# Will this change to a Trainium2 kernel pass its check?

The kernel runs 3 model parts in a row (nomic, lumina, bloom560) on the 8 cores of one Trainium2 chip. It is written with Tile and Bass and kept as a source tree under src/, which a build step joins into one file. The check builds it, runs it in the instruction-level simulator with the race detector on, and compares the outputs with a reference. The source before the change passes.

## The change

~~~diff
--- a/src/common/attn.py
+++ b/src/common/attn.py
@@ -74,22 +74,29 @@
         pe.wait(*ready)
         for _ in self.score_steps(0):
             warm(self.k, 5, 1)
+        self.max_rows(0)
+        scores = self.begin_scores(1)
         for i in range(n):
-            scores = self.score_steps(i + 1) if i + 1 < n else iter(())
             values = self.value_steps(i - 1) if i else iter(())
-            self.max_rows(i)
-            for _ in range(3):
-                next(scores, None)
             pe.wait(self.rows)
             for b in range(self.kt):
+                if b == self.kt - 1 and i + 1 < n:
+                    for _ in scores:
+                        pass
+                    self.max_rows(i + 1)
+                    scores = self.begin_scores(i + 2)
                 self.exp_step(i, b)
-                next(scores, None)
+                if b < self.kt - 1:
+                    next(scores, None)
                 if b % 2:
                     next(values, None)
-            for _ in scores:
-                pass
             for _ in values:
                 pass
         for _ in self.value_steps(n - 1):
             pass
+    def begin_scores(self, i):
+        scores = self.score_steps(i) if i < len(self.items) else iter(())
+        for _ in range(3):
+            next(scores, None)
+        return scores
 
--- a/src/common/exchange.py
+++ b/src/common/exchange.py
@@ -22,11 +22,11 @@
         self.transfers = GROUPS[self.group]
         self.outs = {name: self.dram[buf][:, :] if buf in self.dram else self.k.at(buf)[:] for name, (buf, _) in self.transfers.items()}
         self.cc = self.stack.enter_context(self.k.tc.collective(replica_groups=ALL, shared_outs=list(self.outs.values()), sems=len(self.outs)))
-    def send(self, name, src, first=False):
+    def send(self, name, src):
         pattern, form = self.transfers[name][1]
         out, sem = self._out_and_sem(name)
         inc = self.cc.remote_dma_broadcast_einops(out, src, remote_sem=sem, **{form: pattern})
-        self.cc.wait_inc(sem, inc, acquire=[out], block_collective=first)
+        self.cc.wait_inc(sem, inc, acquire=[out])
     def send_to_first(self, name, src, store=None):
         (out, sem), n = self._out_and_sem(name), src.shape[0]
         for arm in self.k.tc.SwitchCoreId([EngineType.Pool, EngineType.SP], n=ARMS):
--- a/src/schedule.py
+++ b/src/schedule.py
@@ -69,12 +69,11 @@
     for q in range(4):
         with section(k, f"lumina_h{q}"):
             l_oproj.quarter(k, q)
-        ex.send(f"h2_{q}", k.at(f"l_h{q}")[:].rearrange("p b j -> p (b j)"), first=q == 0)
-        if q == 0:
-            with section(k, "bloom_keys"):
-                cache.keys(k, range(8, 16), 2, act_only=True)
-                warm(k, 4, 20)
+        ex.send(f"h2_{q}", k.at(f"l_h{q}")[:].rearrange("p b j -> p (b j)"))
     ex.send("x16", k.at("b_x16")[:].rearrange("p b t -> p (b t)"))
+    with section(k, "bloom_keys"):
+        cache.keys(k, range(8, 16), 2, act_only=True)
+        warm(k, 4, 20)
 def after(n, side):
     for _ in range(n):
         yield
@@ -87,7 +86,7 @@
         l_ffn.take(k)
         l_ffn.hidden(k, 0, iter(()))
         l_ffn.down(k, 0, iter(()))
-    ex.send("b_part0", k.at("b_part0")[:].rearrange("p b t -> p (b t)"), first=True)
+    ex.send("b_part0", k.at("b_part0")[:].rearrange("p b t -> p (b t)"))
     ex.send("sum0", flat(k.at("l_part0")))
     side = after(8, b_attend.steps(k))
     with section(k, "lumina_ffn1"):
@@ -101,7 +100,7 @@
         l_ffn.down(k, 2, both(side, rows))
         for _ in both(side, rows):
             pass
-    ex.send("b_mix", k.at("b_mix")[:], first=True)
+    ex.send("b_mix", k.at("b_mix")[:])
     ex.send("sum2", flat(k.at("l_part0")))
     send_y1(k, ex, 0, [])
     with section(k, "lumina_ffn3"):
~~~

## Review

The diff reorders scores, row maxima and exponentials in src/common/attn.py and drops block_collective from src/common/exchange.py. The first hunk comes first: which tiles do score_steps, max_rows, exp_step and value_steps read and write?

~~~text
$ cat -n src/common/attn.py | sed -n '1,80p'
1	from src.common.names import EXP, MAX, MUL, X
2	from src.common.warm import warm
3	class Attention:
4	    def __init__(self, k, prefix, items, kt, finish=None):
5	        self.items, self.finish = items, finish
6	        self.nc, self.k, self.l, self.kt = k.nc, k, k, kt
7	        self.b = {n: k.at(n) for n in ("qT", "kT", "v")} | {"mix": k.at(f"{prefix}_mix")}
8	        for n in ("part", "negm", "recip", f"{prefix}_pT"):
9	            self.b[n[-2:] if n[-2:] == "pT" else n] = [k.at(f"{n}{i}") for i in range(2)]
10	        self.bank, self.free = k.bank, k.free
11	        self.s_turn = self.t_turn = 0
12	        self.maxed, self.exped, self.pt_free, self.negm_free = {}, {}, {}, {}
13	    def score_steps(self, i):
14	        h, t0, t1 = self.items[i]
15	        pe, dve = self.l.pe, self.l.dve
16	        nk = self.kt * 128
17	        part, negm = self.b["part"][i % 2], self.b["negm"][i % 2]
18	        chunks = [(c, min(512, nk - c)) for c in range(0, nk, 512)]
19	        for t in range(t0, t1):
20	            for j, (c, w) in enumerate(chunks):
21	                bank = self.s_turn % 3
22	                self.s_turn += 1
23	                pe.wait(self.free[bank])
24	                done = pe.tick(self.nc.tensor.matmul(self.bank(bank)[:, 0:w], self.b["qT"][:, h, t * 128 : t * 128 + 128], self.b["kT"][:, h, c : c + w], start=True, stop=True))
25	                dve.wait(done)
26	                self.free[bank] = dve.tick(self.nc.vector.tensor_reduce(part[:, t - t0, j : j + 1], self.bank(bank)[:, 0:w], X, MAX))
27	                yield
28	        dve.wait(dve.now, self.negm_free.get(i % 2))
29	        self.maxed[i] = dve.tick(self.nc.vector.tensor_reduce(negm[:, 0 : t1 - t0], part[:, 0 : t1 - t0, 0 : len(chunks)], X, MAX, negate=True))
30	    def max_rows(self, i):
31	        h, t0, t1 = self.items[i]
32	        pe, act = self.l.pe, self.l.act
33	        bank = 3 + self.t_turn % 3
34	        self.t_turn += 1
35	        pe.wait(self.free[bank], self.maxed[i])
36	        for t in range(t0, t1):
37	            done = pe.tick(self.nc.tensor.matmul(self.bank(bank)[64:65, (t - t0) * 128 : (t - t0) * 128 + 128], self.b["negm"][i % 2][:, t - t0 : t - t0 + 1], self.k.ident, start=True, stop=True))
38	        self.negm_free[i % 2] = done
39	        act.wait(done)
40	        self.free[bank] = self.rows = act.tick(self.nc.scalar.copy(self.b["qT"][64:65, h, t0 * 128 : t1 * 128], self.bank(bank)[64:65, 0 : (t1 - t0) * 128]))
41	    def exp_step(self, i, b):
42	        h, t0, t1 = self.items[i]
43	        pe, act = self.l.pe, self.l.act
44	        w = (t1 - t0) * 128
45	        bank = 3 + self.t_turn % 3
46	        self.t_turn += 1
47	        pe.wait(self.free[bank])
48	        done = pe.tick(self.nc.tensor.matmul(self.bank(bank)[:, 0:w], self.b["kT"][:, h, b * 128 : b * 128 + 128], self.b["qT"][:, h, t0 * 128 : t1 * 128], start=True, stop=True))
49	        act.wait(done, self.pt_free.get(i % 2) if b == 0 else None)
50	        self.exped[i] = self.free[bank] = act.tick(self.nc.scalar.activation(self.b["pT"][i % 2][:, b, 0:w], self.bank(bank)[:, 0:w], EXP, scale=0.125))
51	    def value_steps(self, i):
52	        h, t0, t1 = self.items[i]
53	        pe, dve, n = self.l.pe, self.l.dve, t1 - t0
54	        bank = 6 + i % 2
55	        out = self.bank(bank)[:, 0 : n * 65].rearrange("p (t e) -> p t e", t=n)
56	        pe.wait(self.free[bank], self.exped[i])
57	        for t in range(n):
58	            for b in range(self.kt):
59	                inst = self.nc.tensor.matmul(out[:, t, :], self.b["pT"][i % 2][:, b, t * 128 : t * 128 + 128], self.b["v"][:, b, h, :], start=b == 0, stop=b == self.kt - 1)
60	            if t == n - 1:
61	                self.pt_free[i % 2] = done = pe.tick(inst)
62	            yield
63	        recip = self.b["recip"][i % 2]
64	        dve.wait(done)
65	        got = dve.tick(self.nc.vector.reciprocal(recip[:, 0:n], out[:, :, 64]))
66	        dve.wait(got)
67	        mix = self.b["mix"][:, t0:t1, h * 64 : h * 64 + 64]
68	        self.mixed = self.free[bank] = dve.tick(self.nc.vector.tensor_tensor(mix, out[:, :, 0:64], recip[:, 0:n].unsqueeze(2).to_broadcast([128, n, 64]), MUL))
69	        if self.finish and h == self.items[-1][0]:
70	            yield
71	            self.finish(t0, t1, self.mixed)
72	    def run(self, ready):
73	        n, pe = len(self.items), self.l.pe
74	        pe.wait(*ready)
75	        for _ in self.score_steps(0):
76	            warm(self.k, 5, 1)
77	        for i in range(n):
78	            scores = self.score_steps(i + 1) if i + 1 < n else iter(())
79	            values = self.value_steps(i - 1) if i else iter(())
80	            self.max_rows(i)
~~~

Lines 13-68 show the rotation: scores use banks 0-2, row maxima and exponentials banks 3-5, values banks 6-7, each behind free, with maxed set at generator exhaustion. The schedule hunk moves bloom_keys behind the sends; what surrounds it in src/schedule.py, and which sections lie between the sends?

~~~text
$ cat -n src/schedule.py | sed -n '1,80p'
1	from src.bloom import attend as b_attend
2	from src.bloom import cache, final, setup
3	from src.bloom import ffn as b_ffn
4	from src.common import consts, heads
5	from src.common.arena import SLAB
6	from src.common.core import Core
7	from src.common.exchange import Exchange
8	from src.common.names import BF
9	from src.common.plan import loads, whole
10	from src.common.section import section
11	from src.common.warm import warm
12	from src.lumina import attend as l_attend
13	from src.lumina import ffn as l_ffn
14	from src.lumina import fold, mod, z
15	from src.lumina import inputs as l_inputs
16	from src.lumina import oproj as l_oproj
17	from src.lumina import qkv as l_qkv
18	from src.nomic import attend, ffn, inputs, oproj, output, qkv
19	def nomic(k, ex):
20	    with section(k, "nomic_qkv"):
21	        inputs.load_weights(k)
22	        inputs.load(k)
23	        k.nc.scalar.preload_act_table_set(k.EXP_LN)
24	        consts.fill(k)
25	        consts.load(k)
26	        heads.fill(k)
27	        k.stream.feed()
28	        warm(k, 7, 14)
29	        qkv.run(k)
30	        consts.table(k, 4)
31	        mod.silu(k)
32	        k.nc.scalar.preload_act_table_set(k.EXP_LN)
33	        fold.fill(k)
34	    with section(k, "nomic_attention"):
35	        attend.run(k)
36	    ex.send("n_mix", k.at("n_send")[:])
37	    with section(k, "modulation"):
38	        mod.product(k, 5)
39	    ex.send("mod", k.at("l_own")[:])
40	    with section(k, "nomic_tail"):
41	        heads.clear_max(k)
42	        warm(k, 7, 8)
43	        oproj.run(k)
44	        ffn.run(k)
45	        k.nc.scalar.preload_act_table_set(k.EXP_LN)
46	        z.run(k)
47	    ex.send("z", k.at("l_z")[:].rearrange("p b c -> p (b c)"))
48	    with section(k, "nomic_rows"):
49	        l_inputs.load(k)
50	        fold.bias(k, 6)
51	        l_inputs.tables(k)
52	        output.run(k)
53	        warm(k, 7, 22)
54	    store_own_y0(k)
55	def lumina(k, ex):
56	    with section(k, "lumina_qkv"):
57	        l_qkv.run(k)
58	    ex.send_to_first("y0", k.at("n_y0")[:].rearrange("p h c -> p (h c)"), lambda: store_y0(k, ex))
59	    ex.next_group()
60	    with section(k, "lumina_attention"):
61	        setup.load(k)
62	        setup.constants(k)
63	        cache.load(k)
64	        l_attend.run(k)
65	    ex.send("l_mix", k.at("l_mix")[:])
66	    with section(k, "lumina_oproj"):
67	        setup.run(k, 1)
68	        l_oproj.run(k)
69	    for q in range(4):
70	        with section(k, f"lumina_h{q}"):
71	            l_oproj.quarter(k, q)
72	        ex.send(f"h2_{q}", k.at(f"l_h{q}")[:].rearrange("p b j -> p (b j)"), first=q == 0)
73	        if q == 0:
74	            with section(k, "bloom_keys"):
75	                cache.keys(k, range(8, 16), 2, act_only=True)
76	                warm(k, 4, 20)
77	    ex.send("x16", k.at("b_x16")[:].rearrange("p b t -> p (b t)"))
78	def after(n, side):
79	    for _ in range(n):
80	        yield
~~~

The exchange hunk drops the argument block_collective from wait_inc in send, so its meaning decides whether sends can still be ordered or met by other increments. Which library and documentation lines define or describe block_collective and wait_inc?

~~~text
$ grep -rnE 'block_collective|def wait_inc' lib/concourse
(library or docs, not printed)
~~~

src/schedule.py lines 69-77 sent h2_0, ran bloom_keys, then h2_1 to h2_3 and x16. The grep pointed to lib/concourse/tile.py lines 727-806, where wait_inc on a collective's slot executes as a Pool instruction under block_collective and, unlike a wait for a kept semaphore, executes nothing by itself otherwise. What must hold there for an unexecuted wait, and what does its absence leave unordered?

~~~text
$ cat -n lib/concourse/tile.py | sed -n '727,806p'
(library or docs, not printed)
~~~

Lines 745-754 of lib/concourse/tile.py showed that a blocking wait on a slot holds this collective's later sends until the count, one named use being a send that takes nothing from the acquired buffers and goes to a destination its peer has only just given up; without block_collective a wait on a slot, though not on a kept semaphore, executes nothing itself. The earlier grep also pointed to lib/concourse/open_sends.py line 656. Which rule does the build enforce there, and would a send without the wait be refused?

~~~text
$ cat -n lib/concourse/open_sends.py | sed -n '600,670p'
(library or docs, not printed)
~~~

Lines 653-657 of lib/concourse/open_sends.py tie that refusal to sends counting on their own local_sem, while the printed send passes only remote_sem, so this rule does not reach it. The exchange hunk shows GROUPS mapping names to destination buffers; which destinations, groups and slots does src/common/exchange.py give?

~~~text
$ cat -n src/common/exchange.py | sed -n '1,75p'
1	from contextlib import ExitStack
2	from concourse.libnrt import PhysicalAddress, get_dma_mask_from_physical, logical_to_physical_core_id
3	from concourse.mybir import EngineType
4	CORES = 8
5	ARMS = 256
6	ALL = [list(range(CORES))]
7	GATHER, SCATTER = ("R p c -> S p R c", "repeat"), ("R p s f -> s p R f", "rearrange")
8	FIRST = ("to core 0", None)
9	GROUPS = (
10	    {"mod": ("l_mod", GATHER), "n_mix": ("n_recv", SCATTER), "z": ("l_zs", GATHER), "y0": ("y0_rows", FIRST)},
11	    {"l_mix": ("l_recv", SCATTER), "x16": ("b_x16s", GATHER), **{f"h2_{q}": (f"l_h2_{q}", GATHER) for q in range(4)},
12	     "b_part0": ("b_px", GATHER), "sum0": ("l_sum0", SCATTER), "sum1": ("l_sum1", SCATTER)},
13	    {"b_mix": ("b_every", GATHER), "b_parts": ("b_parts", GATHER), "sum2": ("l_sum2", SCATTER), "sum3": ("l_sum3", SCATTER),
14	     **{f"y1_{q}": (f"y1_rows{q}", FIRST) for q in range(4)}},
15	)
16	class Exchange:
17	    def __init__(self, k, dram):
18	        self.k, self.dram, self.stack, self.group = k, dram, ExitStack(), -1
19	    def next_group(self):
20	        self.stack.close()
21	        self.group += 1
22	        self.transfers = GROUPS[self.group]
23	        self.outs = {name: self.dram[buf][:, :] if buf in self.dram else self.k.at(buf)[:] for name, (buf, _) in self.transfers.items()}
24	        self.cc = self.stack.enter_context(self.k.tc.collective(replica_groups=ALL, shared_outs=list(self.outs.values()), sems=len(self.outs)))
25	    def send(self, name, src, first=False):
26	        pattern, form = self.transfers[name][1]
27	        out, sem = self._out_and_sem(name)
28	        inc = self.cc.remote_dma_broadcast_einops(out, src, remote_sem=sem, **{form: pattern})
29	        self.cc.wait_inc(sem, inc, acquire=[out], block_collective=first)
30	    def send_to_first(self, name, src, store=None):
31	        (out, sem), n = self._out_and_sem(name), src.shape[0]
32	        for arm in self.k.tc.SwitchCoreId([EngineType.Pool, EngineType.SP], n=ARMS):
33	            rank = arm.logical % CORES
34	            if rank == 0:
35	                self.cc.wait_inc(sem, sum(_mask(arm, r).bit_count() for r in range(1, CORES)), acquire=[out])
36	                if store:
37	                    store()
38	            else:
39	                to = _address(arm, 0)
40	                self.cc.remote_dma(out[n * rank : n * rank + n, :], src, remote_sem=sem, pid=to.pnc, routing_id=to.rid, dma_engine_mask=_mask(arm, rank))
41	    def _out_and_sem(self, name):
42	        return self.outs[name], self.cc.sems[list(self.transfers).index(name)]
43	    def close(self):
44	        self.stack.close()
45	def _physical(arm, rank):
46	    return logical_to_physical_core_id(arm.logical - arm.logical % CORES + rank, int(arm) // 128)
47	def _address(arm, rank):
48	    return PhysicalAddress.from_phys(_physical(arm, rank))
49	def _mask(arm, rank):
50	    return get_dma_mask_from_physical(_physical(arm, rank), _physical(arm, 0))
~~~

src/common/exchange.py lines 9-15 and 23-24 showed destinations declared as shared_outs when a group opens, h2_0, x16, b_part0 and sum0 in group 1, b_mix and sum2 in group 2. Where are l_h2_, b_x16s, b_px, b_every, l_sum, b_parts and the attention tiles of the first hunk placed, and who reads them?

~~~text
$ grep -rnE 'l_h2_|b_x16|b_px|b_every|l_sum[0-3]?|"b_parts"|y1_rows|b_pT|l_pT|"negm|l_part0|"l_h\{|l_recv|cache\.keys|def keys' src
src/bloom/first.py:9:    done = dve.do([], nc.vector.tensor_reduce, flat, k.at("b_px")[:].rearrange("p r c -> p c r"), X, ADD)
src/bloom/first.py:11:    done = dve.do([done], nc.vector.tensor_tensor, k.at("b_x16")[:], k.at("b_part0")[:], gate, MUL)
src/bloom/first.py:12:    res = k.at("b_x16s")[:, 0, :].rearrange("p (b t) -> p b t", b=KB)
src/bloom/first.py:13:    return dve.do([done], nc.vector.tensor_tensor, k.at("b_x")[:], k.at("b_x16")[:], res, ADD)
src/bloom/final.py:6:    done = dve.do([], nc.vector.tensor_reduce, total[:].rearrange("p b t -> p (b t)"), k.at("b_parts")[:].rearrange("p r c -> p c r"), X, ADD)
src/bloom/plan.py:13:        at, ("b_part0", f, F32), ("b_x16", f, F32), ("b_x", f, BF), ("b_c", f, F32), ("b_sq", f, BF), ("b_ln", (128, 16), F32), ("b_r", (128, 16), F32), ("b_t", f, F32),
src/bloom/plan.py:16:        ("b_pT", (128, 4, 32), BF), ("b_mix", (128, 16), BF), ("b_x1", f, F32), ("b_xb", f, BF),
src/bloom/ffn.py:23:    yield from product(k, "b_o", 4, 0, lambda i: k.at("b_every")[:, i, :], 8, KB, [])
src/bloom/cache.py:13:def keys(k, seqs, bank, act_only=False):
src/bloom/attend.py:51:    pn, pT = k.at("b_pn"), k.at("b_pT")
src/schedule.py:72:        ex.send(f"h2_{q}", k.at(f"l_h{q}")[:].rearrange("p b j -> p (b j)"), first=q == 0)
src/schedule.py:75:                cache.keys(k, range(8, 16), 2, act_only=True)
src/schedule.py:77:    ex.send("x16", k.at("b_x16")[:].rearrange("p b t -> p (b t)"))
src/schedule.py:91:    ex.send("sum0", flat(k.at("l_part0")))
src/schedule.py:105:    ex.send("sum2", flat(k.at("l_part0")))
src/schedule.py:116:    ex.send("b_parts", k.at("b_part")[:])
src/schedule.py:147:    dram = {name: nc.dram_tensor(name, [n, 1536], BF) for name, n in (("y0_rows", 640), *((f"y1_rows{q}", 256) for q in range(4)))}
src/common/attn.py:8:        for n in ("part", "negm", "recip", f"{prefix}_pT"):
src/common/attn.py:17:        part, negm = self.b["part"][i % 2], self.b["negm"][i % 2]
src/common/attn.py:37:            done = pe.tick(self.nc.tensor.matmul(self.bank(bank)[64:65, (t - t0) * 128 : (t - t0) * 128 + 128], self.b["negm"][i % 2][:, t - t0 : t - t0 + 1], self.k.ident, start=True, stop=True))
src/common/plan.py:11:    over = pack(end(kept), ("l_sum0", (128, 8, 384), BF), ("l_rows0", (32, 1536), BF))
src/common/plan.py:14:        end(folded), ("b_x16s", (128, 8, 128), F32), ("b_px", (128, 8, 128), F32), ("b_every", (128, 8, 16), BF), ("l_mix", (128, 8, 192), BF), ("b_parts", (128, 8, 128), F32),
src/common/plan.py:18:        *((f"{n}{i}", s, t) for i in range(2) for n, s, t in (("part", (128, 4, 3), F32), ("negm", (128, 4), BF), ("recip", (128, 4), F32))),
src/common/plan.py:25:    sum1 = pack(end(third), ("l_sum1", (128, 8, 384), BF))
src/common/plan.py:26:    h = pack(ring[f"ring{KEPT.stop}"].at, ("l_recv", (128, 8, 192), BF), *((f"l_h2_{q}", (128, 8, 384), BF) for q in range(4)))
src/common/plan.py:28:    rows = {f"l_rows{q}": Buffer(recv2[n].at, [32, 1536], BF) for q, n in ((1, "l_mix"), (2, "b_px"), (3, "b_x16s"))}
src/common/plan.py:29:    late = {f"l_sum{q}": Buffer(h[f"l_h2_{q - 2}"].at, [128, 8, 384], BF) for q in (2, 3)}
src/common/exchange.py:11:    {"l_mix": ("l_recv", SCATTER), "x16": ("b_x16s", GATHER), **{f"h2_{q}": (f"l_h2_{q}", GATHER) for q in range(4)},
src/common/exchange.py:12:     "b_part0": ("b_px", GATHER), "sum0": ("l_sum0", SCATTER), "sum1": ("l_sum1", SCATTER)},
src/common/exchange.py:13:    {"b_mix": ("b_every", GATHER), "b_parts": ("b_parts", GATHER), "sum2": ("l_sum2", SCATTER), "sum3": ("l_sum3", SCATTER),
src/common/exchange.py:14:     **{f"y1_{q}": (f"y1_rows{q}", FIRST) for q in range(4)}},
src/lumina/plan.py:20:    attn = pack(at, ("l_pT0", (128, KT, 512), BF), ("l_pT1", (128, KT, 512), BF), ("b_keys", (128, 16, 2, 4, 64), BF))
src/lumina/plan.py:22:        heads, ("l_res", (128, KB, OWN), F32), *((f"l_h{q}", (128, KB, 32), BF) for q in range(4)), ("l_c", (128, KB, OWN), F32),
src/lumina/ffn.py:12:    x, hid = k.at(f"l_h2_{q}")[:].rearrange("p r (b j) -> p b r j", b=KB), k.at(f"l_hid{q % 2}")
src/lumina/ffn.py:50:    parts, yT, x = k.at(f"l_sum{q}"), k.at(f"l_yT{q % 2}"), k.at("l_res")[:, :, 32 * q : 32 * q + 32]
src/lumina/oproj.py:10:    flat = k.at("l_recv")[:].rearrange("p r e -> p (r e)")
src/lumina/oproj.py:45:    k.act.do([], nc.scalar.copy, k.at("b_x16")[:], x[:, 0:8, 0:16])
src/lumina/oproj.py:53:    dve.do([done], nc.vector.tensor_tensor, k.at(f"l_h{q}")[:], c, spread(mod(k, 3)), ADD)
~~~

The grep put the destinations in src/common/plan.py: b_x16s and b_px after folded, l_h2_0 to l_h2_3 at ring, l_sum2 and l_sum3 on the bytes of l_h2_0 and l_h2_1, l_rows2 and l_rows3 on b_px and b_x16s. Which regions do l_sum0, l_sum1 and ring share, and with what?

~~~text
$ cat -n src/common/plan.py | sed -n '1,40p'
1	from src.bloom import plan as bloom
2	from src.common.arena import SLAB, Buffer, end, pack
3	from src.common.names import BF, F32
4	from src.lumina import plan as lumina
5	from src.nomic import plan as nomic
6	SLOTS, KEPT = 28, range(10, 21)
7	def whole():
8	    const = pack(0, ("ident", (128, 128), BF), ("ones", (128, 128), BF), ("rows", (128, 128), BF), ("table", (128, 128), F32), ("eps", (128, 2), F32))
9	    kept = lumina.persist(end(const))
10	    folded = lumina.folded(end(kept))
11	    over = pack(end(kept), ("l_sum0", (128, 8, 384), BF), ("l_rows0", (32, 1536), BF))
12	    recv1 = pack(end(folded), ("l_zs", (128, 8, 768), BF), ("n_recv", (96, 8, 160), BF))
13	    recv2 = pack(
14	        end(folded), ("b_x16s", (128, 8, 128), F32), ("b_px", (128, 8, 128), F32), ("b_every", (128, 8, 16), BF), ("l_mix", (128, 8, 192), BF), ("b_parts", (128, 8, 128), F32),
15	    )
16	    heads = pack(
17	        max(end(recv1), end(recv2)), ("qT", (128, 3, 1024), BF), ("kT", (128, 3, 1280), BF), ("v", (128, 10, 3, 65), BF),
18	        *((f"{n}{i}", s, t) for i in range(2) for n, s, t in (("part", (128, 4, 3), F32), ("negm", (128, 4), BF), ("recip", (128, 4), F32))),
19	    )
20	    ring = pack(SLAB - SLOTS * 4096, *((f"ring{i}", (128, 2048), BF) for i in range(SLOTS)))
21	    first = nomic.work(end(heads))
22	    second = lumina.work(heads["qT"].at, end(heads))
23	    low = bloom.persist(end(second))
24	    third = {**bloom.work(end(low))}
25	    sum1 = pack(end(third), ("l_sum1", (128, 8, 384), BF))
26	    h = pack(ring[f"ring{KEPT.stop}"].at, ("l_recv", (128, 8, 192), BF), *((f"l_h2_{q}", (128, 8, 384), BF) for q in range(4)))
27	    n_w = {"n_w": Buffer(folded["l_w"].at, [128, 3, 6, 192], BF)}
28	    rows = {f"l_rows{q}": Buffer(recv2[n].at, [32, 1536], BF) for q, n in ((1, "l_mix"), (2, "b_px"), (3, "b_x16s"))}
29	    late = {f"l_sum{q}": Buffer(h[f"l_h2_{q - 2}"].at, [128, 8, 384], BF) for q in (2, 3)}
30	    assert end(over) <= end(folded) and end(first) <= ring["ring0"].at and end(h) <= SLAB
31	    assert end(sum1) <= ring[f"ring{KEPT.start}"].at, f"{end(sum1)} past slot {KEPT.start} at {ring[f'ring{KEPT.start}'].at}"
32	    parts = [const, kept, folded, over, recv1, recv2, heads, first, second, low, third, sum1, ring, h, late, n_w, rows]
33	    out = {name: b for part in parts for name, b in part.items()}
34	    assert sum(map(len, parts)) == len(out), "two buffers of one name"
35	    return out
36	def loads(ins):
37	    n_o, n_ffn = nomic.loads(ins)
38	    l_qkv, l_o, l_ffn = lumina.loads(ins)
39	    return lumina.loads_mod(ins) + n_o + n_ffn[:18] + l_qkv + n_ffn[18:], l_o + l_ffn + bloom.loads(ins)
~~~

The same grep placed l_pT0, l_pT1 and b_keys with one pack at src/lumina/plan.py line 20, and l_h0 to l_h3 from heads at line 22. Which of these tiles share bytes with qT, kT, l_pT or b_keys, so that the moved bloom_keys section or the reordered attention could meet another tenant?

~~~text
$ cat -n src/lumina/plan.py | sed -n '1,50p'
1	from src.common.arena import pack
2	from src.common.names import BF, F32
3	from src.common.stream import matrix
4	from src.lumina.config import KB, KT, OWN
5	def persist(at):
6	    return pack(
7	        at, ("l_cond", (128, 2, 12), F32), ("l_c12", (128, 12), BF), ("l_own", (128, 9), F32), ("l_mod", (128, 8, 9), F32), ("l_scale", (128, 2, 12), F32),
8	        ("l_shift", (128, 12), BF), ("l_xT", (128, 6, OWN), BF), ("l_ln", (128, OWN), F32), ("l_r", (128, OWN), F32),
9	    )
10	def folded(at):
11	    return pack(at, ("l_w", (128, 6, 576), BF), ("l_wt", (128, 576), F32), ("l_bias", (128, 576), BF), ("l_ones", (128, 128), BF))
12	def work(heads, at):
13	    front = pack(
14	        at, ("l_c6", (128, 6, OWN), F32), ("l_sq6", (128, 6, OWN), BF), ("l_z", (128, 6, OWN), BF),
15	        ("l_cos", (128, KT, 32), BF), ("l_sin", (128, KT, 32), BF), ("l_gain", (128, 2, 64), BF), ("l_tabs", (128, 2, 2, KT, 64), BF),
16	        *((f"l_{n}{i}", s, t) for i in range(2) for n, s, t in (
17	            ("raw", (128, 6, 64), BF), ("ra", (128, 6, 64), BF), ("rb", (128, 6, 64), BF), ("rot", (128, 6, 64), BF),
18	            ("sqh", (128, 6, 64), BF), ("ss", (128, 6), F32), ("lnh", (128, 6), F32), ("rs", (128, 6), F32))),
19	    )
20	    attn = pack(at, ("l_pT0", (128, KT, 512), BF), ("l_pT1", (128, KT, 512), BF), ("b_keys", (128, 16, 2, 4, 64), BF))
21	    tail = pack(
22	        heads, ("l_res", (128, KB, OWN), F32), *((f"l_h{q}", (128, KB, 32), BF) for q in range(4)), ("l_c", (128, KB, OWN), F32),
23	        *((f"l_{n}{i}", (128, 256), F32) for i in range(2) for n in ("tanh", "silu")), *((f"l_hid{i}", (128, 4, 256), BF) for i in range(2)),
24	    )
25	    over = {**pack(tail["l_tanh0"].at, ("l_mT", (128, KB, OWN), BF), ("l_sq", (128, KB, OWN), BF)), **pack(tail["l_h0"].at, ("l_xb", (128, KB, OWN), BF))}
26	    assert tail["l_hid1"].end <= attn["b_keys"].at and tail["l_res"].end <= at
27	    down = pack(attn["b_keys"].at, *((f"l_part{i}", (128, 8, KB, 32), BF) for i in range(2)))
28	    last = pack(tail["l_c"].at, ("l_y0", (128, KB, 32), F32), ("l_y1", (128, KB, 32), F32), ("l_yT0", (128, KB, 32), BF), ("l_yT1", (128, KB, 32), BF))
29	    sums = pack(tail["l_hid1"].end, ("l_s", (128, 4, KB * 32), F32))
30	    return {**front, **attn, **tail, **over, **down, **last, **sums}
31	def loads_mod(ins):
32	    w = ins["lumina_w_mod"]
33	    return [("l_wmod", (128, 4, 384), [(0, w[u * 512 : u * 512 + 512, c * 384 : c * 384 + 384])]) for c in range(3) for u in range(3)]
34	def loads(ins):
35	    qkv = []
36	    for u in range(4):
37	        rows = slice(u * 384, u * 384 + 384)
38	        qkv.append(("l_qkv", (128, 3, 576), [(192 * i, ins[f"lumina_w_{n}"][rows, :]) for i, n in enumerate("kqv")]))
39	    ffn = [unit for n in ("gate", "up", "down") for unit in matrix(f"l_{n}", ins[f"lumina_w_{n}"], 4, 512)]
40	    return qkv, matrix("l_o", ins["lumina_w_o"], 4, 512), ffn
~~~

src/lumina/plan.py lines 20 and 27 put l_part0 and l_part1 on the first bytes of b_keys, and src/common/plan.py line 22 packs tail over qT. The diff moves cache.keys behind the sends, so its reads of b_keys come nearer the writes of l_part0. Which engines read b_keys in src/bloom/cache.py, and what does act_only change?

~~~text
$ cat -n src/bloom/cache.py | sed -n '1,40p'
1	from src.common.lanes import Load
2	from src.common.names import BF
3	def load(k):
4	    for name, buf in (("k_past", "b_keys"), ("v_past", "b_vv")):
5	        sem, src, dst = Load(k.tc, buf), k.ins["bloom560_" + name], k.at(buf)
6	        for b in range(16):
7	            if name == "k_past":
8	                pieces = [(dst[:, b].rearrange("p h j e -> p h (j e)"), src[b].rearrange("h (p j) e -> p h (j e)", j=4))]
9	            else:
10	                pieces = [(dst[:, b, :, 64 * h : 64 * h + 64], src[b, h].rearrange("(p j) e -> p j e", j=4)) for h in range(2)]
11	            for to, ap in pieces:
12	                k.t[buf] = sem.tick(k.nc.sync.dma_start(to, ap))
13	def keys(k, seqs, bank, act_only=False):
14	    nc, pe, src = k.nc, k.pe, k.at("b_keys")
15	    for b in seqs:
16	        at = bank + b % 2
17	        ps = k.bank(at, BF)[:, 0:512].rearrange("p (j c) -> p j c", j=4)
18	        pe.wait(k.free[at], k.t["b_keys"])
19	        for j in range(4):
20	            for h in range(2):
21	                inst = nc.tensor.transpose(ps[64 * h : 64 * h + 64, j, :], src[:, b, h, j, :], k.ident)
22	        done = pe.tick(inst)
23	        lane, copy = (k.dve, nc.vector.tensor_copy) if b % 2 and not act_only else (k.act, nc.scalar.copy)
24	        k.free[at] = lane.do([done], copy, k.at("b_kT")[:, b, :, :], ps)
~~~

src/bloom/cache.py lines 18-24 showed PE transposing b_keys and ACT alone copying to b_kT under act_only, banks 2 and 3 behind free. The seqs 8-15 lie in the upper half of b_keys, where l_part1 may reach. After x16, where does src/schedule.py write the partial sums, open group 2 and reach the other two hunks?

~~~text
$ cat -n src/schedule.py | sed -n '78,135p'
78	def after(n, side):
79	    for _ in range(n):
80	        yield
81	    yield from side
82	def both(*sides):
83	    while [side for side in sides if next(side, side) is not side]:
84	        yield
85	def lumina_ffn_and_bloom(k, ex):
86	    with section(k, "lumina_ffn0"):
87	        l_ffn.take(k)
88	        l_ffn.hidden(k, 0, iter(()))
89	        l_ffn.down(k, 0, iter(()))
90	    ex.send("b_part0", k.at("b_part0")[:].rearrange("p b t -> p (b t)"), first=True)
91	    ex.send("sum0", flat(k.at("l_part0")))
92	    side = after(8, b_attend.steps(k))
93	    with section(k, "lumina_ffn1"):
94	        l_ffn.hidden(k, 1, side)
95	        l_ffn.down(k, 1, side)
96	    ex.send("sum1", flat(k.at("l_part1")))
97	    ex.next_group()
98	    with section(k, "lumina_ffn2"):
99	        rows = l_ffn.rows(k, 0)
100	        l_ffn.hidden(k, 2, both(side, rows))
101	        l_ffn.down(k, 2, both(side, rows))
102	        for _ in both(side, rows):
103	            pass
104	    ex.send("b_mix", k.at("b_mix")[:], first=True)
105	    ex.send("sum2", flat(k.at("l_part0")))
106	    send_y1(k, ex, 0, [])
107	    with section(k, "lumina_ffn3"):
108	        side = both(l_ffn.rows(k, 1), after(12, l_ffn.rows(k, 2)), after(9, b_ffn.steps(k)))
109	        l_ffn.hidden(k, 3, side)
110	        l_ffn.down(k, 3, side)
111	    ex.send("sum3", flat(k.at("l_part1")))
112	    send_y1(k, ex, 1, [0, 1])
113	    with section(k, "bloom_parts"):
114	        for _ in side:
115	            pass
116	    ex.send("b_parts", k.at("b_part")[:])
117	    send_y1(k, ex, 2, [2])
118	    with section(k, "lumina_rows3"):
119	        warm(k, 4, 8)
120	        for _ in l_ffn.rows(k, 3, 3):
121	            pass
122	    send_y1(k, ex, 3, [3])
123	    with section(k, "bloom_final"):
124	        final.run(k)
125	    k.nc.scalar.dma_start(k.outs[2][:, :], k.at("b_y2")[:])
126	def flat(part):
127	    return part[:].rearrange("p r b j -> p r (b j)")
128	def quarter(k, q):
129	    return k.outs[1][:, :].rearrange("(h r j) c -> h r j c", h=2, r=8)[q // 2, :, q % 2 * 32 : q % 2 * 32 + 32, :]
130	def send_y1(k, ex, q, stores):
131	    rows = lambda i: ex.outs[f"y1_{i}"].rearrange("(r j) c -> r j c", r=8)[1:]
132	    k.nc.scalar.dma_start(quarter(k, q)[0], k.at(f"l_rows{q}")[:])
133	    ex.send_to_first(f"y1_{q}", k.at(f"l_rows{q}")[:], lambda: [k.nc.sync.dma_start(quarter(k, i)[1:], rows(i)) for i in stores])
134	def store_own_y0(k):
135	    out, y0 = k.outs[0], k.at("n_y0")
~~~

src/schedule.py lines 86-97 showed ffn0 then ffn1, and group 2 opening only after hidden 1, so l_sum2 and l_sum3 follow reads traced earlier. The name l_ffn points to src/lumina/ffn.py. Which PSUM banks do hidden and down claim, and what stands between keys transposing b_keys and the writes of l_part0 and l_part1?

~~~text
$ cat -n src/lumina/ffn.py | sed -n '1,72p'
1	from src.bloom import first
2	from src.common.names import ADD, BF, MUL, TANH
3	from src.lumina.config import FB, KB
4	from src.lumina.mod import mod
5	def take(k):
6	    units = {n: [k.stream.take(f"l_{n}", *([None] if n == "down" else [])) for _ in range(3)] for n in ("gate", "up", "down")}
7	    k.t["l_units"] = units
8	    k.t["l_gate"], k.t["l_up"] = (lambda b, f, n=n: units[n][b // 4][:, b % 4, f * 128 : f * 128 + 128] for n in ("gate", "up"))
9	    k.t["l_down"] = lambda b, o: units["down"][o // 4][:, b, o % 4 * 128 : o % 4 * 128 + 128]
10	def hidden(k, q, side):
11	    nc, pe, act, dve = k.nc, k.pe, k.act, k.dve
12	    x, hid = k.at(f"l_h2_{q}")[:].rearrange("p r (b j) -> p b r j", b=KB), k.at(f"l_hid{q % 2}")
13	    act_free = k.t.get(f"l_hid_free{q % 2}")
14	    for f in range(FB):
15	        i = f % 2
16	        banks, done = (4 + i, 6 + i), []
17	        tanh, silu = k.at(f"l_tanh{i}"), k.at(f"l_silu{i}")
18	        for bank, w in zip(banks, (k.t["l_gate"], k.t["l_up"])):
19	            ps = k.bank(bank)[:, 0:256]
20	            pe.wait(k.free[bank])
21	            for b in range(KB):
22	                inst = nc.tensor.matmul(ps, w(b, f), x[:, b], start=b == 0, stop=b == KB - 1)
23	            done.append(pe.tick(inst))
24	            if bank == banks[0]:
25	                t = act.do([done[0], k.t.get(f"l_tanh{i}")], nc.scalar.activation, tanh[:], ps, TANH, scale=0.5)
26	                s = k.free[bank] = k.t[f"l_tanh{i}"] = dve.do([t], nc.vector.scalar_tensor_tensor, silu[:], tanh[:], 1.0, ps, ADD, MUL)
27	            next(side, None)
28	        if (q, f) == (3, FB - 1):
29	            for unit in k.t["l_units"]["gate"] + k.t["l_units"]["up"]:
30	                k.stream.release(unit, done[1])
31	        k.free[banks[1]] = k.t["l_hid"] = dve.do([s, done[1], act_free], nc.vector.scalar_tensor_tensor, hid[:, f, :], silu[:], 0.5, ps, MUL, MUL)
32	def down(k, q, side):
33	    nc, pe, act = k.nc, k.pe, k.act
34	    part, hid = k.at(f"l_part{q % 2}"), k.at(f"l_hid{q % 2}")
35	    pe.wait(k.t["l_hid"], *(unit.ready for unit in k.t["l_units"]["down"]))
36	    for o in range(0, KB, 2):
37	        bank = 4 + o // 2 % 4
38	        pe.wait(k.free[bank])
39	        for i in range(2):
40	            for b in range(FB):
41	                inst = nc.tensor.matmul(k.bank(bank)[:, 256 * i : 256 * i + 256], k.t["l_down"](b, o + i), hid[:, b, :], start=b == 0, stop=b == FB - 1)
42	        done = pe.tick(inst)
43	        src = k.bank(bank).rearrange("p (o r j) -> p o r j", o=2, r=8)
44	        taken = first.part(k, o, src, done) if q == 0 and o < 8 else None
45	        k.free[bank] = act.do([done, taken], nc.scalar.copy, part[:, :, o : o + 2, :].rearrange("p r o j -> p o r j"), src)
46	        next(side, None)
47	    k.t[f"l_hid_free{q % 2}"] = done
48	def rows(k, q, pe_bank=None):
49	    nc, pe, act, dve = k.nc, k.pe, k.act, k.dve
50	    parts, yT, x = k.at(f"l_sum{q}"), k.at(f"l_yT{q % 2}"), k.at("l_res")[:, :, 32 * q : 32 * q + 32]
51	    bank = pe_bank or 3
52	    if pe_bank:
53	        total = k.bank(bank)[:, 0:384]
54	        pe.wait(k.free[bank])
55	        for r in range(8):
56	            inst = nc.tensor.matmul(total, k.ident, parts[:, r, :], start=r == 0, stop=r == 7)
57	        done = pe.tick(inst)
58	    else:
59	        s = k.at("l_s")
60	        total = s[:, 0, :]
61	        for n in range(4):
62	            dve.do([], nc.vector.tensor_tensor, s[:, n, :], parts[:, n, :], parts[:, n + 4, :], ADD)
63	            yield
64	        for n, m in ((0, 2), (1, 3), (0, 1)):
65	            done = dve.do([dve.now], nc.vector.tensor_tensor, s[:, n, :], s[:, n, :], s[:, m, :], ADD)
66	            yield
67	    gate = mod(k, 5).unsqueeze(2).to_broadcast([128, KB, 32])
68	    k.free[bank] = done = dve.do([done, k.free[bank], k.t.get(f"l_y{q % 2}")], nc.vector.tensor_tensor, k.at(f"l_y{q % 2}")[:], total.rearrange("p (b j) -> p b j", b=KB), gate, MUL)
69	    yield
70	    ready = k.t[f"l_y{q % 2}"] = dve.do([done, k.t.get(f"l_yT{q % 2}")], nc.vector.tensor_tensor, yT[:], k.at(f"l_y{q % 2}")[:], x, ADD)
71	    yield
72	    for half in range(2):
~~~

src/lumina/ffn.py lines 35-45 showed down writing part by ACT behind a PE tick, in banks 4-7; hidden uses banks 4-7 too. Left open are the ring slots under l_h2_1 to l_h2_3 while a peer finishes its projection, and the lines of section and warm, which were not read. Does the changed kernel pass the check?

## Verdict

1. The change issues max_rows(i+1) and three score steps of item i+2 before the last exponential of item i, drops Pool's blocking waits behind h2_0, b_part0 and b_mix, and moves bloom_keys behind x16.
2. Attention: attn.py 28-29 sets maxed when scores drain, and the new loop drains them before max_rows(i+1). An early negm write waits for negm_free (line 28), already set by max_rows(i). Banks 3-5 rotate behind free (lines 35, 47), pT behind pt_free (line 49). Each wait names an instruction already issued, so in-order queues close no cycle. The row-64 write touches the columns of its own item; that items are disjoint is likely, unread.
3. bloom_keys: l_part0 and l_part1 share bytes with b_keys (lumina/plan.py 20, 27). Both are written by ACT after a tick of PE matmuls that follow the transposes (ffn.py 41-45). Banks 2 and 3 wait for free (cache.py 18).
4. Sends: tile.py 727-806 keeps readers of out waiting for arrivals without the blocking wait. Destinations are shared_outs of their group (exchange.py 24); l_sum2 and l_sum3 reuse l_h2_0 and l_h2_1, but group 2 opens after hidden 1 (schedule.py 94-97).
5. The heaviest risk is an earlier h2_1 to h2_3 or sum0 landing on bytes a peer still uses. Ring use under l_h2 was not read and stays open; l_recv and l_h2_0 beside it already arrived without a blocking wait ahead, so a clash is unlikely. Warm on bank 4 after quarter 3 is also open, likely harmless.

Forecast: passes.

## The check

~~~text
tile_stack_nomic_lumina_bloom560.py: 45 modules, 1599 lines
Relative error of output 0 in the simulator: 3.199e-03
Relative error of output 1 in the simulator: 3.839e-03
Relative error of output 2 in the simulator: 5.302e-03
1 passed
~~~

## What the pass rests on

The changed kernel passed, with relative errors of 3.199e-03, 3.839e-03 and 5.302e-03, so it neither races nor blocks in the simulator. In the changed run, pe.wait(self.rows) is the printed PE wait on the row copy of max_rows. Does src/common/section.py, imported in src/schedule.py line 10, leave accesses inside a section to manual waits?

~~~text
$ cat -n src/common/section.py | sed -n '1,50p'
1	from contextlib import contextmanager
2	@contextmanager
3	def section(k, name):
4	    done = {}
5	    with k.tc.tile_critical(name=name, done=done):
6	        yield
7	        k.pool.wait(k.pe.now, k.act.now, k.dve.now, k.pool.now)
8	        k.nc.gpsimd.nop().then_inc(k.mark, 1)
9	        aps = (getattr(x, "bass_ap", None) for inst in k.nc.cur_bb.bb.instructions for x in (*inst.ins, *inst.outs))
10	        used = {ap.tensor.name for ap in aps if ap is not None}
11	        done[k.mark, 1] = [t[:] for t in (*k.arena.tensors.values(), *k.arena.psum) if t.name in used]
~~~

It is open whether other waits would cover the row copy if pe.wait(self.rows) were taken away. src/bloom/cache.py line 1 imports from src/common/lanes.py, the likely home of wait, tick and do. Does a lane's wait carry over what other lanes have seen, or does it hold only the named tick?

~~~text
$ cat -n src/common/lanes.py | sed -n '1,70p'
1	class Lane:
2	    def __init__(self, tc, engine, name):
3	        self.engine, self.name = engine, name
4	        self.sem, self.count, self.seen = tc.alloc_semaphore(name), 0, {}
5	    def tick(self, inst):
6	        inst.then_inc(self.sem, 1)
7	        self.count += 1
8	        return self, self.count
9	    def wait(self, *tickets):
10	        for ticket in tickets:
11	            source, count = ticket or (self, 0)
12	            if self.seen.get(source.name, 0) < count:
13	                self.engine.wait_ge(source.sem, count)
14	                self.seen[source.name] = count
15	    def do(self, tickets, call, *args, **kw):
16	        self.wait(*tickets)
17	        return self.tick(call(*args, **kw))
18	    @property
19	    def now(self):
20	        return self, self.count
21	class Load:
22	    def __init__(self, tc, name):
23	        self.sem, self.name, self.count = tc.alloc_semaphore(name), name, 0
24	    def tick(self, inst):
25	        inst.then_inc(self.sem, 16)
26	        self.count += 16
27	        return self, self.count
~~~

src/common/section.py lines 5-11 wrapped a section in one tile_critical with a completion mark, and src/common/lanes.py lines 9-14 showed that a wait emits a wait_ge for each named tick above the count its own lane has already waited for, and carries nothing over from other lanes. What does the check report when the PE wait on the row copy, which the change leaves at the loop top, is taken away?

The line pe.wait(self.rows) orders the ACT copy of max_rows into row 64 of qT (attn.py line 40 before the change) ahead of the PE matmul of exp_step that reads the same columns (line 48). The change moves that copy for item i+1 into item i, yet exp_step(i+1, 0) still waits only for a bank whose last reader, the exponential at block kt-2, precedes the copy on ACT. Score steps wait for DVE ticks. Without the line, PE should read row 64 unordered with the ACT write, a data race.

~~~diff
--- a/src/common/attn.py
+++ b/src/common/attn.py
@@ -78,7 +78,6 @@
         scores = self.begin_scores(1)
         for i in range(n):
             values = self.value_steps(i - 1) if i else iter(())
-            pe.wait(self.rows)
             for b in range(self.kt):
                 if b == self.kt - 1 and i + 1 < n:
                     for _ in scores:
~~~

The build should succeed and the simulator run should stop with the race detector's RaceCondition on the qT bytes, between the Activation copy of max_rows and the PE matmul of exp_step, likely in the first attention section.

~~~text
tile_stack_nomic_lumina_bloom560.py: 45 modules, 1598 lines
E   concourse.bass_interp.WorkerRaceCondition: Worker process crashed during simulation: 1 (exit code 1), 2 (exit code 1), 3 (exit code 1), 4 (exit code 1), 5 (exit code 1), 6 (exit code 1), 7 (exit code 1), 8 (exit code 1)
E   Worker 1 raised bass_rust.RaceCondition: Single-core race (core 0)
E   READ(timed_kernel/qT_162) without proper synchronization with prior op WRITE(timed_kernel/qT_162) which is Activation instruction #38, but this READ is only synchronized with Activation instructions through #37.
E   Prior Instruction I-727 : ACT TensorCopy wait:S[mark]>=1 out=[dt.bfloat16@timed_kernel/qT_162_set+196608:[[3072, 1], [1, 256]]] in=[dt.float32@banks2_set+66048:[[1024, 1], [1, 256]]]  update:S[act]++1 layer=timed_kernel
E   Current Instruction I-737 :  PE Matmult out=[dt.float32@banks4_set:[[1024, 128], [1, 256]]] in=[dt.bfloat16@timed_kernel/qT_162_set:[[3072, 128], [1, 256]], dt.bfloat16@timed_kernel/kT_164_set:[[3840, 128], [1, 128]]] start_tensor_calc=True stop_tensor_calc=True tile_size=(128, 128) tile_position=(0, 0)  update:S[pe]++1 layer=timed_kernel
E   Prior WRITE AP: PhysicalAccessPattern(ap=[[3072, 1], [1, 256]], offset=196608, dtype=dt.bfloat16, dynamic_ap_info=None, memref='timed_kernel/qT_162', memsetref='timed_kernel/qT_162_set', shape_register=None, bass_ap=None)
E   Current READ AP: PhysicalAccessPattern(ap=[[3072, 128], [1, 256]], offset=0, dtype=dt.bfloat16, dynamic_ap_info=None, memref='timed_kernel/qT_162', memsetref='timed_kernel/qT_162_set', shape_register=None, bass_ap=None)
E   Shadow view of prior WRITE:423
E   Shadow view of current READ:425
E   Prior Instruction Traceback:
E     File "test_sim_stack_nomic_lumina_bloom560.py", line 1161, in test_tile_stack_nomic_lumina_bloom560
E       _rtest()
E     File "test_sim_stack_nomic_lumina_bloom560.py", line 867, in test_tile_stack_nomic_lumina_bloom560
E       _ret = tile_stack_nomic_lumina_bloom560_kernel(tc, ins, outs)
E     File "src/main.py:8, in tile_stack_nomic_lumina_bloom560_kernel
E       schedule__run(tc, ins, outs)
E     File "src/schedule.py:152, in schedule__run
E       schedule__nomic(k, ex)
E     File "src/schedule.py:35, in schedule__nomic
E       nomic_attend__run(k)
E     File "src/nomic/attend.py:6, in nomic_attend__run
E       common_attn__Attention(k, "n", nomic_config__ITEMS, nomic_config__KT, finish).run([*k.t["heads"], k.t["ones"], k.t["zeroed"]])
E     File "src/common/attn.py:77, in run
E       self.max_rows(0)
E     File "src/common/attn.py:40, in max_rows
E       self.free[bank] = self.rows = act.tick(self.nc.scalar.copy(self.b["qT"][64:65, h, t0 * 128 : t1 * 128], self.bank(bank)[64:65, 0 : (t1 - t0) * 128]))
E   Current Instruction Traceback:
E     File "test_sim_stack_nomic_lumina_bloom560.py", line 1161, in test_tile_stack_nomic_lumina_bloom560
E       _rtest()
E     File "test_sim_stack_nomic_lumina_bloom560.py", line 867, in test_tile_stack_nomic_lumina_bloom560
E       _ret = tile_stack_nomic_lumina_bloom560_kernel(tc, ins, outs)
E     File "src/main.py:8, in tile_stack_nomic_lumina_bloom560_kernel
E       schedule__run(tc, ins, outs)
E     File "src/schedule.py:152, in schedule__run
E       schedule__nomic(k, ex)
E     File "src/schedule.py:35, in schedule__nomic
E       nomic_attend__run(k)
E     File "src/nomic/attend.py:6, in nomic_attend__run
E       common_attn__Attention(k, "n", nomic_config__ITEMS, nomic_config__KT, finish).run([*k.t["heads"], k.t["ones"], k.t["zeroed"]])
E     File "src/common/attn.py:87, in run
...
E     File "src/common/attn.py:48, in exp_step
E       done = pe.tick(self.nc.tensor.matmul(self.bank(bank)[:, 0:w], self.b["kT"][:, h, b * 128 : b * 128 + 128], self.b["qT"][:, h, t0 * 128 : t1 * 128], start=True, stop=True))
E   caused by RuntimeError: in instruction I-737: OpDebugInfo(OpDebugInfoData { op_name: None, tensorizer_id: None, filename: Some("tile_stack_nomic_lumina_bloom560.py"), lineno: Some(826), bass_funcname: Some("common_attn__Attention.exp_step"), kernel_name: Some("test_tile_stack_nomic_lumina_bloom560:timed_kernel"), 
E   (The other workers' errors are in this exception's `raised`, and on stderr.)
1 failed
~~~

## Why

In src/common/attn.py, max_rows has ACT copy the negated maxima into row 64 of qT, and exp_step's PE matmul reads those columns. The changed loop issues the copy for item i+1 before item i's last exp_step, and pe.wait(self.rows) at the next iteration's top still precedes item i+1's first exp_step. The changed kernel passed; with that wait removed, worker 1 raised RaceCondition on qT, an ACT write at #38 against a PE read synchronized through #37. That race involved the copy of max_rows(0), ahead of the loop, so the runs do not isolate the later copies, the dropped blocking waits or the moved bloom_keys. In these runs, the exp_step matmuls that read row 64 of qT held with PE waiting for the row copy, and one raced without that wait.

Read before the verdict: src/common/attn.py:1-80, src/schedule.py:1-80, lib/concourse/tile.py:727-806, lib/concourse/open_sends.py:600-670, src/common/exchange.py:1-75, src/common/plan.py:1-40, src/lumina/plan.py:1-50, src/bloom/cache.py:1-40, src/schedule.py:78-135, src/lumina/ffn.py:1-72.
